# Will this change to a Trainium2 kernel pass its check?

The kernel runs 3 model parts in a row (whispe, codegen350, persimmon) on the 8 cores of one Trainium2 chip. It is written with Tile and Bass and kept as a source tree under src/, which a build step joins into one file. The check builds it, runs it in the instruction-level simulator with the race detector on, and compares the outputs with a reference. The source before the change passes.

## The change

~~~diff
--- a/src/common/ffn.py
+++ b/src/common/ffn.py
@@ -23,17 +23,14 @@
             own = hid[:, m, :].rearrange("p (j s t) -> p s j t", s=8, t=SLICE)
             emit(m, own, at[i].rearrange("p (s j t) -> p s j t", s=8, t=SLICE))
 def down_tile(k, name, bank, pairs, j, out):
-    wide = out.shape[1] // 512
-    ps = k.banks.f32(name, bank, wide)
-    for n in range(wide):
+    for n in range(out.shape[1] // 512):
+        ps, at = k.banks.f32(name, bank + n), slice(512 * n, 512 * (n + 1))
         for i, (left, right) in enumerate(pairs):
             k.nc.tensor.matmul(
-                ps[:, n, :], lhsT=left[:, PARTS * j : PARTS * (j + 1)], rhs=right[:, 512 * n : 512 * (n + 1)],
-                start=i == 0, stop=i == len(pairs) - 1,
+                ps[:, 0, :], lhsT=left[:, PARTS * j : PARTS * (j + 1)], rhs=right[:, at], start=i == 0, stop=i == len(pairs) - 1
             )
-        at = slice(512 * n, 512 * (n + 1))
         if n % 2:
-            k.nc.scalar.copy(out=out[:, at], in_=ps[:, n, :])
+            k.nc.scalar.copy(out=out[:, at], in_=ps[:, 0, :])
         else:
-            k.nc.vector.tensor_copy(out=out[:, at], in_=ps[:, n, :])
+            k.nc.vector.tensor_copy(out=out[:, at], in_=ps[:, 0, :])
 
--- a/src/schedule.py
+++ b/src/schedule.py
@@ -38,7 +38,8 @@
     w_norm.load(k)
     w_qkv.load(k)
     k.stream.run(w_plan.LOADS + c_plan.LOADS)
-    k.local_rows(k.take("w.xl"), k.ins["whispe_x"], w.TILES)
+    k.nc.gpsimd.memset(k.take("w.xl")[w.MINE :, :], 0.0)
+    k.local_rows(k["w.xl"], k.ins["whispe_x"], w.TILES)
     w_attend.prepare(k)
     for one in (w_out.load, w_up.load, w_hand.load, c_rotary.load, c_norm.load, c_up.load, c_hand.load):
         one(k)
@@ -50,9 +51,11 @@
     k.stream.run(p_plan.UP_LOADS)
     w_attend.run(k)
     c_rotary.tables(k)
-    w_out.run(k, w.LEAD, 2, "e.h0")
-    w_out.run(k, w.TRAIL, 0, "e.h1")
+    w_out.project(k, w.LEAD, 2)
+    w_out.hand_on(k, w.LEAD, 0, "e.h0", "w.hl0")
+    w_out.project(k, w.TRAIL, 2)
     w_up.run(k, w.LEAD, "e.h0", 4, 2)
+    w_out.hand_on(k, w.TRAIL, 0, "e.h1", "w.hl1")
     k.stream.run(p_plan.DOWN_LOADS)
     w_down.run(k, LEAD, (0, 2, 4, 6))
     w_up.run(k, w.TRAIL, "e.h1", 0, 4)
--- a/src/whispe/out_proj.py
+++ b/src/whispe/out_proj.py
@@ -2,26 +2,27 @@
 from src.common.norms import normalize
 from src.common.params import add_row, columns, row
 from src.common.transpose import BLOCKS, turn_rows
-from src.common.types import ALU
 def load(k):
     row(k, "w.bo", k.ins["whispe_b_o"])
     columns(k, "w.gm", k.ins["whispe_g_m"], BLOCKS)
     columns(k, "w.bm", k.ins["whispe_b_m"], BLOCKS)
-def run(k, rows, bank, landing):
-    nc, wo, n = k.nc, k["w.wo"], rows.stop - rows.start
-    for name in ("w.x1", "w.z", "w.hl"):
-        if name not in k.live:
-            k.take(name)
-    mixg, x1 = mixed(k, rows.start, rows.stop), k["w.x1"]
-    ps = k.banks.f32("w_out", bank, 2)
+def project(k, rows, bank):
+    nc, wo, mixg = k.nc, k["w.wo"], mixed(k, rows.start, rows.stop)
+    k.live[f"w.sum{rows.start}"] = ps = k.banks.f32("w_out", bank, 2)
     for half in range(2):
         cols, out = slice(512 * half, 512 * (half + 1)), ps[rows, half, :]
         add_row(k, out, "w.bo", cols, start=True, stop=False)
+        nc.tensor.matmul(out, lhsT=k.consts.ident[:, rows], rhs=k["w.xl"][:, cols], start=False, stop=False)
         for r in range(8):
             nc.tensor.matmul(out, lhsT=mixg[:, r, :], rhs=wo[:, r, cols], start=False, stop=r == 7)
-    nc.vector.tensor_tensor(out=x1[rows, :], in0=ps[rows].rearrange("p a b -> p (a b)"), in1=k["w.xl"][rows, :], op=ALU.add)
-    normalize(k, k["w.z"], x1, rows)
-    hl = k["w.hl"][:, :, rows]
-    turn_rows(k, "w_turn2", bank, hl, k["w.z"], rows)
-    k.exchange.gather(hidden(k, landing, n), hl, "R p b c -> S p R b c")
+def hand_on(k, rows, bank, landing, hl):
+    for name in ("w.x1", "w.z", hl):
+        if name not in k.live:
+            k.take(name)
+    rows_ps = k[f"w.sum{rows.start}"][:].rearrange("p a b -> p (a b)")
+    normalize(k, k["w.z"], rows_ps, rows)
+    k.nc.scalar.copy(out=k["w.x1"][rows, :], in_=rows_ps[rows])
+    turn_rows(k, "w_turn2", bank, k[hl][:], k["w.z"], rows)
+    flat = "p r b c -> p r (b c)"
+    k.exchange.gather(hidden(k, landing, rows.stop - rows.start).rearrange(flat), k[hl][:].rearrange("p b c -> p (b c)"))
 
--- a/src/whispe/plan.py
+++ b/src/whispe/plan.py
@@ -16,7 +16,7 @@
 ]
 WORK = [
     Buffer("w.x", (128, 6, 1024), BF16, "start", "w.norm"),
-    Buffer("w.xl", (96, 1024), BF16, "start", "w.out"),
+    Buffer("w.xl", (128, 1024), BF16, "start", "w.out"),
     Buffer("w.junk", (128, 1024), BF16, "start", "w.norm"),
     Buffer("w.h", (128, 8, 768), BF16, "w.norm", "w.attend"),
     Buffer("w.q", (128, 2, 768), BF16, "start", "w.attend"),
@@ -26,7 +26,8 @@
     Buffer("w.mix", (128, 768), BF16, "w.attend", "w.out"),
     Buffer("w.x1", (96, 1024), F32, "w.out", "w.late"),
     Buffer("w.z", (96, 1024), BF16, "w.out", "w.out"),
-    Buffer("w.hl", (128, 8, 96), BF16, "w.out", "w.up"),
+    Buffer("w.hl0", (128, 8, 64), BF16, "w.out", "w.late"),
+    Buffer("w.hl1", (128, 8, 32), BF16, "w.out", "w.late"),
     Buffer("w.hid", (128, 4, 768), BF16, "w.up", "w.late"),
     Buffer("w.part", (128, 6, 1024), BF16, "w.down", "w.late"),
     Buffer("w.y", (96, 1024), BF16, "w.hand", "c.late"),
~~~

## Review

Which stages run between the moved calls in the schedule?

~~~text
$ cat -n src/schedule.py | sed -n '1,80p'
1	from src.codegen350 import attend as c_attend
2	from src.codegen350 import config as c
3	from src.codegen350 import down as c_down
4	from src.codegen350 import ffn_up as c_up
5	from src.codegen350 import hand_over as c_hand
6	from src.codegen350 import norm_in as c_norm
7	from src.codegen350 import plan as c_plan
8	from src.codegen350 import qkv as c_qkv
9	from src.codegen350 import rotary as c_rotary
10	from src.common import landing
11	from src.common.norms import EXP_SET
12	from src.persimmon import down as p_down
13	from src.persimmon import ffn_up as p_up
14	from src.persimmon import finish as p_finish
15	from src.persimmon import norm_in as p_norm
16	from src.persimmon import plan as p_plan
17	from src.whispe import attend as w_attend
18	from src.whispe import config as w
19	from src.whispe import ffn_down as w_down
20	from src.whispe import ffn_up as w_up
21	from src.whispe import hand_over as w_hand
22	from src.whispe import norm_in as w_norm
23	from src.whispe import out_proj as w_out
24	from src.whispe import plan as w_plan
25	from src.whispe import qkv as w_qkv
26	STAGES = (
27	    "start", "w.norm", "w.qkv", "w.attend", "w.out", "w.up", "w.down", "w.hand", "c.norm", "w.late", "c.qkv",
28	    "c.attend", "c.up", "c.down", "c.hand", "p.norm", "c.late", "p.up", "p.down", "p.finish", "end",
29	)
30	LEAD, TRAIL = range(4), range(4, 6)
31	C_LEAD, C_TRAIL = range(2, 4), range(2)
32	def shards():
33	    return {**w_plan.SHARDS, **c_plan.SHARDS, **p_plan.SHARDS}
34	def buffers(tables):
35	    weights = [*w_plan.WEIGHTS, *c_plan.WEIGHTS, *p_plan.WEIGHTS]
36	    return [*tables, *landing.BUFFERS, *weights, *w_plan.WORK, *c_plan.WORK, *p_plan.WORK]
37	def load(k):
38	    w_norm.load(k)
39	    w_qkv.load(k)
40	    k.stream.run(w_plan.LOADS + c_plan.LOADS)
41	    k.local_rows(k.take("w.xl"), k.ins["whispe_x"], w.TILES)
42	    w_attend.prepare(k)
43	    for one in (w_out.load, w_up.load, w_hand.load, c_rotary.load, c_norm.load, c_up.load, c_hand.load):
44	        one(k)
45	    for one in (p_norm.load, p_up.load, p_finish.load):
46	        one(k)
47	    k.consts.late()
48	def run(k):
49	    w_norm.run(k, w_qkv.Projections(k).step)
50	    k.stream.run(p_plan.UP_LOADS)
51	    w_attend.run(k)
52	    c_rotary.tables(k)
53	    w_out.run(k, w.LEAD, 2, "e.h0")
54	    w_out.run(k, w.TRAIL, 0, "e.h1")
55	    w_up.run(k, w.LEAD, "e.h0", 4, 2)
56	    k.stream.run(p_plan.DOWN_LOADS)
57	    w_down.run(k, LEAD, (0, 2, 4, 6))
58	    w_up.run(k, w.TRAIL, "e.h1", 0, 4)
59	    w_hand.run(k, w.LEAD, LEAD, 2)
60	    w_down.run(k, TRAIL, (4, 6))
61	    k.nc.scalar.preload_act_table_set(EXP_SET)
62	    c_norm.run(k, 0)
63	    w_hand.run(k, w.TRAIL, TRAIL, 2)
64	    c_attend.prepare(k)
65	    c_qkv.run(k, 4)
66	    w_hand.to_rank0(k, w.LEAD, LEAD)
67	    w_hand.to_rank0(k, w.TRAIL, TRAIL)
68	    c_attend.maxima(k, 1)
69	    c_attend.run(k, 1)
70	    c_up.run(k, c.LEAD, 2)
71	    c_down.run(k, C_LEAD, (4, 6))
72	    k.nc.scalar.preload_act_table_set(EXP_SET)
73	    c_attend.maxima(k, 0)
74	    c_attend.run(k, 0)
75	    c_hand.run(k, c.LEAD, C_LEAD, 2)
76	    c_up.run(k, c.TRAIL, 0)
77	    k.nc.scalar.preload_act_table_set(EXP_SET)
78	    p_norm.run(k, 2)
79	    c_down.run(k, C_TRAIL, (4, 6))
80	    c_hand.run(k, c.TRAIL, C_TRAIL, 2)
~~~

The schedule shows w_up.run for LEAD with the arguments 4, 2 at line 55, which in the change stands between w_out.project and w_out.hand_on of TRAIL; the trailing sum is on bank 2. Which files exist under src?

~~~text
$ wc -l src/*
    1 src/NAME
  206 src/build.py
   29 src/codegen350/attend.py
    7 src/codegen350/config.py
   11 src/codegen350/down.py
   14 src/codegen350/ffn_up.py
   16 src/codegen350/hand_over.py
   13 src/codegen350/norm_in.py
   42 src/codegen350/plan.py
   22 src/codegen350/qkv.py
   26 src/codegen350/rotary.py
   42 src/common/arena.py
   85 src/common/attention.py
   11 src/common/banks.py
   40 src/common/consts.py
   14 src/common/exchange.py
   38 src/common/ffn.py
   17 src/common/finish.py
   25 src/common/kit.py
   23 src/common/landing.py
   40 src/common/norms.py
   22 src/common/params.py
   21 src/common/stream.py
   14 src/common/transpose.py
   11 src/common/types.py
   32 src/main.py
    6 src/persimmon/config.py
   12 src/persimmon/down.py
   32 src/persimmon/ffn_up.py
   17 src/persimmon/finish.py
   14 src/persimmon/norm_in.py
   27 src/persimmon/plan.py
   85 src/schedule.py
   55 src/whispe/attend.py
    6 src/whispe/config.py
   12 src/whispe/ffn_down.py
   15 src/whispe/ffn_up.py
   16 src/whispe/hand_over.py
   50 src/whispe/norm_in.py
   26 src/whispe/out_proj.py
   41 src/whispe/plan.py
   35 src/whispe/qkv.py
 1271 total
~~~

The schedule does not show how the arguments 4 and 2 given at line 55 are used. Which banks does the Whispe up-projection claim, and with what tile names?

~~~text
$ cat -n src/whispe/ffn_up.py | sed -n '1,60p'
1	from src.common.ffn import scale_block, up
2	from src.common.landing import hidden
3	from src.common.params import tall_columns
4	from src.common.types import ACT
5	from src.whispe.config import HIDDEN
6	def load(k):
7	    tall_columns(k, "w.bup", k.ins["whispe_b_up"], HIDDEN // 128)
8	def run(k, rows, landing, bank, group):
9	    if "w.hid" not in k.live:
10	        k.take("w.hid")
11	    h = hidden(k, landing, rows.stop - rows.start)
12	    def emit(m, out, pre):
13	        k.nc.scalar.activation(out=out, in_=pre, func=ACT.Gelu_apprx_tanh, bias=k["w.bup"][:, m : m + 1])
14	    positions = k["w.hid"][:, :, 8 * rows.start : 8 * rows.stop]
15	    up(k, "w_up", h, k["w.wup"], positions, bank, group, emit, lambda kb: scale_block(k, h, kb, k["w.gm"], k["w.bm"]))
~~~

The listing gave the files of src, and src/whispe/ffn_up.py line 15 passes bank 4 and group 2 to up in src/common/ffn.py. Which banks does up take with bank 4 and group 2, and how did down_tile hold its banks?

~~~text
$ cat -n src/common/ffn.py | sed -n '1,38p'
1	from src.common.types import ALU, PARTS, SLICE
2	def scale_block(k, h, kb, gain, bias):
3	    at = h[:, :, kb, :]
4	    k.nc.vector.tensor_scalar(
5	        out=at, in0=at, scalar1=gain[:, kb : kb + 1], scalar2=bias[:, kb : kb + 1], op0=ALU.mult, op1=ALU.add
6	    )
7	def up(k, name, h, w, hid, bank, group, emit, before=None):
8	    blocks, rows = h.shape[2], h.shape[3]
9	    n = 8 * rows
10	    per = 512 // n
11	    for first in range(0, hid.shape[1], group):
12	        ps = k.banks.f32(name, bank + first // per, group // per)
13	        at = [ps[:, i // per, n * (i % per) : n * (i % per + 1)] for i in range(group)]
14	        for kb in range(blocks):
15	            if before and first == 0:
16	                before(kb)
17	            for i, m in enumerate(range(first, first + group)):
18	                k.nc.tensor.matmul(
19	                    at[i], lhsT=w[:, kb, PARTS * m : PARTS * (m + 1)], rhs=h[:, :, kb, :],
20	                    start=kb == 0 and i % per == 0, stop=kb == blocks - 1, skip_group_check=per > 1,
21	                )
22	        for i, m in enumerate(range(first, first + group)):
23	            own = hid[:, m, :].rearrange("p (j s t) -> p s j t", s=8, t=SLICE)
24	            emit(m, own, at[i].rearrange("p (s j t) -> p s j t", s=8, t=SLICE))
25	def down_tile(k, name, bank, pairs, j, out):
26	    wide = out.shape[1] // 512
27	    ps = k.banks.f32(name, bank, wide)
28	    for n in range(wide):
29	        for i, (left, right) in enumerate(pairs):
30	            k.nc.tensor.matmul(
31	                ps[:, n, :], lhsT=left[:, PARTS * j : PARTS * (j + 1)], rhs=right[:, 512 * n : 512 * (n + 1)],
32	                start=i == 0, stop=i == len(pairs) - 1,
33	            )
34	        at = slice(512 * n, 512 * (n + 1))
35	        if n % 2:
36	            k.nc.scalar.copy(out=out[:, at], in_=ps[:, n, :])
37	        else:
38	            k.nc.vector.tensor_copy(out=out[:, at], in_=ps[:, n, :])
~~~

With n = 8 x 64 = 512 for LEAD, per is 1 and up would take banks 4, 5 and then 6, 7 if the rows of LEAD are 64 and the hidden blocks 4; bank pairs depend on k.banks. How does banks.py place tiles in PSUM?

~~~text
$ cat -n src/common/banks.py | sed -n '1,11p'
1	from src.common.types import BF16, F32, PARTS
2	BANK = 2048
3	WIDE = 512
4	class Banks:
5	    def __init__(self, pool):
6	        self.pool = pool
7	    def f32(self, name, bank, count=1, parts=PARTS):
8	        assert 0 <= bank and bank + count <= 8
9	        return self.pool.tile([parts, count, WIDE], F32, offset=bank * BANK, name=name)
10	    def bf16(self, name, bank, shape):
11	        return self.pool.tile(list(shape), BF16, offset=bank * BANK, name=name)
~~~

The buffers w.hl0, w.hl1 and the widened w.xl in the change are placed by an arena. How does arena.py pick offsets?

~~~text
$ cat -n src/common/arena.py | sed -n '1,42p'
1	from dataclasses import dataclass
2	from concourse import mybir
3	ALIGN = 64
4	LIMIT = 190 * 1024
5	@dataclass(frozen=True)
6	class Buffer:
7	    name: str
8	    shape: tuple
9	    dtype: object
10	    born: str
11	    dies: str
12	    @property
13	    def size(self):
14	        n = 4 if self.dtype == mybir.dt.float32 else 2
15	        for d in self.shape[1:]:
16	            n *= d
17	        return -(-n // ALIGN) * ALIGN
18	def pack(buffers, stages):
19	    at = {s: i for i, s in enumerate(stages)}
20	    placed, where = [], {}
21	    for b in buffers:
22	        lo, hi = at[b.born], at[b.dies]
23	        assert lo <= hi, f"{b.name} dies before it is born"
24	        busy = sorted((o, o + s) for o, s, l, h in placed if l <= hi and lo <= h)
25	        spot = 0
26	        for start, end in busy:
27	            if start - spot >= b.size:
28	                break
29	            spot = max(spot, end)
30	        assert spot + b.size <= LIMIT, f"{b.name}: no room at {spot} for {b.size} bytes"
31	        assert b.name not in where, f"{b.name} is listed twice"
32	        placed.append((spot, b.size, lo, hi))
33	        where[b.name] = spot
34	    return where
35	class Arena:
36	    def __init__(self, pool, buffers, stages):
37	        self.pool = pool
38	        self.buffers = {b.name: b for b in buffers}
39	        self.where = pack(buffers, stages)
40	    def take(self, name):
41	        b = self.buffers[name]
42	        return self.pool.tile(list(b.shape), b.dtype, offset=self.where[name], name=name.replace(".", "_"))
~~~

Banks are manual offsets in one pool, and pack shares bytes by stage intervals. What do lines 1 to 41 of the Whispe plan give for births, deaths and sizes?

~~~text
$ cat -n src/whispe/plan.py | sed -n '1,41p'
1	from src.common.arena import Buffer
2	from src.common.stream import Load, blocked, tall, whole
3	from src.common.types import AXES, BF16, F32
4	SHARDS = {
5	    "whispe_w_q": (None, AXES), "whispe_w_k": (None, AXES), "whispe_w_v": (None, AXES),
6	    "whispe_b_q": (AXES,), "whispe_b_k": (AXES,), "whispe_b_v": (AXES,),
7	    "whispe_w_up": (None, AXES), "whispe_b_up": (AXES,), "whispe_w_down": (AXES, None),
8	}
9	WEIGHTS = [
10	    Buffer("w.wq", (128, 8, 128), BF16, "start", "w.qkv"),
11	    Buffer("w.wk", (128, 8, 128), BF16, "start", "w.qkv"),
12	    Buffer("w.wv", (128, 8, 128), BF16, "start", "w.attend"),
13	    Buffer("w.wo", (128, 8, 1024), BF16, "start", "w.out"),
14	    Buffer("w.wup", (128, 8, 512), BF16, "start", "w.late"),
15	    Buffer("w.wdn", (128, 4, 1024), BF16, "start", "w.late"),
16	]
17	WORK = [
18	    Buffer("w.x", (128, 6, 1024), BF16, "start", "w.norm"),
19	    Buffer("w.xl", (96, 1024), BF16, "start", "w.out"),
20	    Buffer("w.junk", (128, 1024), BF16, "start", "w.norm"),
21	    Buffer("w.h", (128, 8, 768), BF16, "w.norm", "w.attend"),
22	    Buffer("w.q", (128, 2, 768), BF16, "start", "w.attend"),
23	    Buffer("w.k", (128, 2, 768), BF16, "start", "w.attend"),
24	    Buffer("w.v", (128, 2, 6, 128), BF16, "start", "w.attend"),
25	    Buffer("w.p", (128, 2, 2, 6, 256), BF16, "w.attend", "w.attend"),
26	    Buffer("w.mix", (128, 768), BF16, "w.attend", "w.out"),
27	    Buffer("w.x1", (96, 1024), F32, "w.out", "w.late"),
28	    Buffer("w.z", (96, 1024), BF16, "w.out", "w.out"),
29	    Buffer("w.hl", (128, 8, 96), BF16, "w.out", "w.up"),
30	    Buffer("w.hid", (128, 4, 768), BF16, "w.up", "w.late"),
31	    Buffer("w.part", (128, 6, 1024), BF16, "w.down", "w.late"),
32	    Buffer("w.y", (96, 1024), BF16, "w.hand", "c.late"),
33	]
34	LOADS = [
35	    Load("w.wk", whole, blocked("whispe_w_k")),
36	    Load("w.wq", whole, blocked("whispe_w_q")),
37	    Load("w.wv", whole, blocked("whispe_w_v")),
38	    Load("w.wo", whole, tall("whispe_w_o")),
39	    Load("w.wup", whole, blocked("whispe_w_up")),
40	    Load("w.wdn", whole, tall("whispe_w_down")),
41	]
~~~

The change drops the spec of gather and flattens both sides. What does exchange.gather do by default, and how does it use its semaphores?

~~~text
$ cat -n src/common/exchange.py | sed -n '1,14p'
1	from src.common.types import CORES, GROUP
2	class Exchange:
3	    def __init__(self, kit, handle):
4	        self.kit, self.handle, self.left = kit, handle, list(handle.sems)
5	    def _send(self, dst, src, **how):
6	        sem = self.left.pop(0)
7	        inc = self.handle.remote_dma_broadcast_einops(dst, src, remote_sem=sem, **how)
8	        self.handle.wait_inc(sem, inc, acquire=[dst])
9	    def gather(self, dst, src, pattern="R p c -> S p R c"):
10	        self._send(dst, src, repeat=pattern)
11	    def scatter(self, dst, src, pattern):
12	        self._send(dst, src, rearrange=pattern)
13	def open_exchange(tc, landings, sends):
14	    return tc.collective(replica_groups=GROUP, shared_outs=landings, sems=sends)
~~~

The plan ends w.z at w.out, while the change writes w.z for TRAIL after w_up.run has taken w.hid, born at w.up. The packing of w.z against w.hid needs the weights of the third model, placed ahead of w.z. Which buffers does the persimmon plan give, with births and deaths?

~~~text
$ cat -n src/persimmon/plan.py | sed -n '1,27p'
1	from src.common.arena import Buffer
2	from src.common.stream import Load, whole
3	from src.common.types import AXES, BF16, F32
4	SHARDS = {"persimmon_w_up": (None, AXES), "persimmon_b_up": (AXES,), "persimmon_w_down": (AXES, None)}
5	WEIGHTS = [
6	    *(Buffer(f"p.wup{i}", (128, 4, 1024), BF16, "w.qkv", "p.up") for i in range(4)),
7	    *(Buffer(f"p.wdn{i}", (128, 2, 2048), BF16, "w.up", "p.down") for i in range(4)),
8	]
9	WORK = [
10	    Buffer("p.z", (64, 1024), BF16, "p.norm", "p.norm"),
11	    Buffer("p.zl", (128, 8, 32), BF16, "p.norm", "p.up"),
12	    Buffer("p.h", (128, 16, 256), BF16, "p.up", "p.up"),
13	    Buffer("p.relu", (128, 2, 256), F32, "p.up", "p.up"),
14	    Buffer("p.hid", (128, 8, 256), BF16, "p.up", "p.down"),
15	    Buffer("p.part", (128, 2, 2048), BF16, "p.down", "p.finish"),
16	    Buffer("p.y", (64, 2048), BF16, "p.finish", "p.finish"),
17	]
18	def _up(i):
19	    half, first = i // 2, 4 * (i % 2)
20	    def source(ins):
21	        rows = ins["persimmon_w_up"].rearrange("(h p k) n -> h p k n", h=2, k=8)
22	        return rows[half][:, first : first + 4, :]
23	    return Load(f"p.wup{i}", whole, source)
24	def _down(i):
25	    return Load(f"p.wdn{i}", whole, lambda ins: ins["persimmon_w_down"].rearrange("(m p) n -> p m n", p=128)[:, 2 * i : 2 * i + 2, :])
26	UP_LOADS = [_up(i) for i in range(4)]
27	DOWN_LOADS = [_down(i) for i in range(4)]
~~~

The change replaces w.hl by two tiles and moves users of w.z, w.hid, w.x1 and w.xl. Which lines over the whole of src use these names, and does any reader of w.hl remain outside out_proj.py?

~~~text
$ grep -rnE 'w\.(hl|z|xl|x1|hid|part|sum)\b|w_z|MINE|down_tile' src
src/schedule.py:41:    k.local_rows(k.take("w.xl"), k.ins["whispe_x"], w.TILES)
src/common/ffn.py:25:def down_tile(k, name, bank, pairs, j, out):
src/whispe/ffn_down.py:1:from src.common.ffn import down_tile
src/whispe/ffn_down.py:4:    if "w.part" not in k.live:
src/whispe/ffn_down.py:5:        k.take("w.part")
src/whispe/ffn_down.py:6:    part = k["w.part"]
src/whispe/ffn_down.py:7:    pairs = [(k["w.hid"][:, m, :], k["w.wdn"][:, m, :]) for m in range(4)]
src/whispe/ffn_down.py:9:        down_tile(k, "w_down", banks[n % len(banks)], pairs, j, part[:, j, :])
src/whispe/ffn_up.py:9:    if "w.hid" not in k.live:
src/whispe/ffn_up.py:10:        k.take("w.hid")
src/whispe/ffn_up.py:14:    positions = k["w.hid"][:, :, 8 * rows.start : 8 * rows.stop]
src/whispe/config.py:6:MINE = 96
src/whispe/hand_over.py:13:        out=k["w.y"][rows, :], in0=ps[rows].rearrange("p a b -> p (a b)"), in1=k["w.x1"][rows, :], op=ALU.add
src/whispe/plan.py:19:    Buffer("w.xl", (96, 1024), BF16, "start", "w.out"),
src/whispe/plan.py:27:    Buffer("w.x1", (96, 1024), F32, "w.out", "w.late"),
src/whispe/plan.py:28:    Buffer("w.z", (96, 1024), BF16, "w.out", "w.out"),
src/whispe/plan.py:29:    Buffer("w.hl", (128, 8, 96), BF16, "w.out", "w.up"),
src/whispe/plan.py:30:    Buffer("w.hid", (128, 4, 768), BF16, "w.up", "w.late"),
src/whispe/plan.py:31:    Buffer("w.part", (128, 6, 1024), BF16, "w.down", "w.late"),
src/whispe/out_proj.py:12:    for name in ("w.x1", "w.z", "w.hl"):
src/whispe/out_proj.py:15:    mixg, x1 = mixed(k, rows.start, rows.stop), k["w.x1"]
src/whispe/out_proj.py:22:    nc.vector.tensor_tensor(out=x1[rows, :], in0=ps[rows].rearrange("p a b -> p (a b)"), in1=k["w.xl"][rows, :], op=ALU.add)
src/whispe/out_proj.py:23:    normalize(k, k["w.z"], x1, rows)
src/whispe/out_proj.py:24:    hl = k["w.hl"][:, :, rows]
src/whispe/out_proj.py:25:    turn_rows(k, "w_turn2", bank, hl, k["w.z"], rows)
src/persimmon/down.py:1:from src.common.ffn import down_tile
src/persimmon/down.py:10:            down_tile(k, "p_down", 4 + 2 * half if j == 0 else 2 * half, pairs, j, part[:, j, cols])
src/codegen350/down.py:1:from src.common.ffn import down_tile
src/codegen350/down.py:9:        down_tile(k, "c_down", banks[n], pairs, j, part[:, j, :])
src/codegen350/config.py:3:MINE = slice(0, 64)
src/codegen350/norm_in.py:1:from src.codegen350.config import MINE
src/codegen350/norm_in.py:11:    normalize(k, z, k["w.y"], MINE)
src/codegen350/norm_in.py:12:    turn_rows(k, "c_turn", bank, hl[:], z, MINE)
~~~

The grep over src shows no w.hl outside out_proj.py and plan.py, and MINE is 96. The load queues are still open: w.xl is loaded with sync and weights by the stream. On which engine does stream.py issue loads, and where does it take the tiles?

~~~text
$ cat -n src/common/stream.py | sed -n '1,21p'
1	from dataclasses import dataclass
2	@dataclass(frozen=True)
3	class Load:
4	    buffer: str
5	    view: object
6	    source: object
7	class Stream:
8	    def __init__(self, kit):
9	        self.kit = kit
10	    def run(self, loads):
11	        k = self.kit
12	        for one in loads:
13	            if one.buffer not in k.live:
14	                k.take(one.buffer)
15	            k.nc.sync.dma_start(out=one.view(k[one.buffer]), in_=one.source(k.ins))
16	def blocked(name):
17	    return lambda ins: ins[name].rearrange("(p k) n -> p k n", k=8)
18	def tall(name):
19	    return lambda ins: ins[name].rearrange("(m p) n -> p m n", p=128)
20	def whole(t):
21	    return t[:]
~~~

Loads run on sync and take tiles in program order, so p.wdn0 at relative bytes 0 to 8191 is taken after w.z at 1536 to 3583 is last used. Which lines of src send with gather or scatter, which define LEAD and TRAIL, and which claim PSUM banks?

~~~text
$ grep -rnE 'exchange\.|LEAD, TRAIL|LEAD =|^(LEAD|TRAIL)|banks\.(f32|bf16)' src
src/schedule.py:30:LEAD, TRAIL = range(4), range(4, 6)
src/common/transpose.py:7:    ps = k.banks.f32(name, bank)
src/common/transpose.py:12:    ps = k.banks.f32("warm", bank)
src/common/finish.py:4:    k.exchange.scatter(got, part, "R (S t) c -> S (R t) c")
src/common/finish.py:13:    k.exchange.gather(box[:, at, :], rows, "R p c -> S R p c")
src/common/attention.py:23:        ps = k.banks.f32(f"{self.tag}_s", self._next("s"), self.wide)
src/common/attention.py:35:        ps = k.banks.f32(f"{self.tag}_row", self.banks["row"])
src/common/attention.py:44:        ps = k.banks.f32(f"{self.tag}_st", self._next("st"))
src/common/attention.py:63:        ps = k.banks.f32(f"{self.tag}_av", self.banks["av"])
src/common/ffn.py:12:        ps = k.banks.f32(name, bank + first // per, group // per)
src/common/ffn.py:27:    ps = k.banks.f32(name, bank, wide)
src/whispe/config.py:4:LEAD = slice(0, 64)
src/whispe/config.py:5:TRAIL = slice(64, 96)
src/whispe/norm_in.py:29:    ps = k.banks.f32("w_turn", 4 + fb % 4)
src/whispe/hand_over.py:10:    ps = k.banks.f32("w_sum", bank, 2)
src/whispe/out_proj.py:16:    ps = k.banks.f32("w_out", bank, 2)
src/whispe/out_proj.py:26:    k.exchange.gather(hidden(k, landing, n), hl, "R p b c -> S p R b c")
src/whispe/attend.py:22:    k.exchange.scatter(mixed(k, rows.start, rows.stop), src, "R p (S c) -> S p R c")
src/whispe/qkv.py:15:                self.ps[x] = k.banks.f32(f"w_{x}", half + 2 * i)
src/whispe/qkv.py:26:    ps = k.banks.f32("w_v", bank)
src/persimmon/ffn_up.py:17:        ps = k.banks.f32("p_up", first // 2, 2)
src/persimmon/norm_in.py:14:    k.exchange.gather(hidden(k, "e.h1", 32).rearrange("p r b c -> p r (b c)"), zl[:].rearrange("p b c -> p (b c)"))
src/persimmon/finish.py:10:    ps = k.banks.f32("p_sum", 4, 4)
src/codegen350/config.py:4:LEAD = slice(32, 64)
src/codegen350/config.py:5:TRAIL = slice(0, 32)
src/codegen350/norm_in.py:13:    k.exchange.gather(hidden(k, "e.h0", 64).rearrange("p r b c -> p r (b c)"), hl[:].rearrange("p b c -> p (b c)"))
src/codegen350/hand_over.py:10:    ps = k.banks.f32("c_sum", bank, 2)
src/codegen350/rotary.py:14:        ps = k.banks.bf16("c_angle", 6 + i, [PARTS, TILES, PARTS])
src/codegen350/rotary.py:20:    ps = k.banks.f32("c_swap", bank)
src/codegen350/qkv.py:8:    ps = [k.banks.f32(f"c_{x}", bank + i) for i, x in enumerate("qkv")]
src/codegen350/qkv.py:18:    vt, v = k.banks.bf16("c_vt", bank, [PARTS, TILES, PARTS]), k["c.v"]
~~~

The library's release of a tile at a manual offset stays unread. Does the changed kernel build, run without a race and match the reference?

## Verdict

1. The change adds the residual by an identity matmul, splits the output projection into project and hand_on, moves TRAIL's hand_on behind w_up LEAD, gives each gather its own source tile and splits down_tile by bank.
2. PSUM: the TRAIL sum holds banks 2 and 3. In ffn.py line 12, with n = 8 x 64 = 512, w_up LEAD takes banks 4, 5, 6 and 7. hand_on turns in bank 0, and w_down, which reuses bank 2, follows it.
3. SBUF, relative to the end of the landings: w.z lies at 1536 to 3583 and w.hid at 16384 to 22527, so the late write of w.z misses w.hid. w.hid shares bytes with w.wo, whose last reader, project of TRAIL, comes before it. p.wdn0 at 0 shares with w.z, but DOWN_LOADS follow hand_on.
4. w.xl: MINE is 96 and the memset fills rows 96 to 127, so the 128-row matmul meets zeros there.
5. Exchange: each send pops its own semaphore and the order stays h0, h1. The flattened views match the default pattern, as in codegen350/norm_in.py line 13. e.h0 is sent into again after the sums that need w_up LEAD.
6. w.hl0 and w.hl1 stay reserved until w.late.
7. The release rule of offset tiles was not read and is open, but every overlap worked through here has its last use before the next take. Weighing most, item 3 comes out without a clash, so the kernel likely passes.

Forecast: passes.

## The check

~~~text
tile_stack_whispe_codegen350_persimmon.py: 40 modules, 1108 lines
Relative error of output 0 in the simulator: 3.464e-03
Relative error of output 1 in the simulator: 5.012e-03
Relative error of output 2 in the simulator: 5.866e-03
1 passed
~~~

## What the pass rests on

The check passed with relative errors of 3.464e-03, 5.012e-03 and 5.866e-03 and no race. Left open was how a tile at a manual offset is released. Which lines of tile.py speak of slots, releases or a deadlock of waiting tiles?

~~~text
$ grep -rnE '[Dd]eadlock|last (use|access|reader)|tile slot|offset: int|offset=' lib/concourse/tile.py
(library or docs, not printed)
~~~

Do the stubs of the Rust parts state what taking a tile at an offset waits for, and what a later use of the older tile does?

~~~text
$ grep -rnE 'offset.*(tile|pool|releas)|releas.*(tile|slot)|deadlock.*(slot|tile)' lib/concourse/tile_rust.pyi
(nothing)
~~~

The grep in tile.py did not show the rule for offsets, and the stub gave nothing. Which docs or skill lines describe pool.tile with an offset?

~~~text
$ grep -rnE 'offset=(N|[0-9a-z_]+).*(release|wait|overlap|tile)|overlapping tile|waits for the (release|users)' docs
(library or docs, not printed)
~~~

The grep pointed to docs/trainium-docs/programming-models/02-tile.md line 48, which begins the rule for overlapping tiles. What does it say of the older tile when the newer one is written?

~~~text
$ cat -n docs/trainium-docs/programming-models/02-tile.md | sed -n '46,56p'
(library or docs, not printed)
~~~

Line 48 of 02-tile.md says that the first write of a tile waits for the last use of tiles written earlier on its bytes. Does the held TRAIL sum in banks 4 and 5 block w_up LEAD, which claims banks 4 to 7?

The choice of banks 2 and 3 for w.sum64 keeps the TRAIL sum, which is held across w_up LEAD, clear of the banks 4 to 7 of w_up. In banks 4 and 5, the first w_up matmul would wait for the last use of the sum in hand_on. The scalar engine keeps program order, and its copy of the sum stands behind the Gelu instructions, which wait for those matmuls. That is a cycle, so the build should refuse the kernel with a deadlock.

~~~diff
--- a/src/schedule.py
+++ b/src/schedule.py
@@ -53,7 +53,7 @@
     c_rotary.tables(k)
     w_out.project(k, w.LEAD, 2)
     w_out.hand_on(k, w.LEAD, 0, "e.h0", "w.hl0")
-    w_out.project(k, w.TRAIL, 2)
+    w_out.project(k, w.TRAIL, 4)
     w_up.run(k, w.LEAD, "e.h0", 4, 2)
     w_out.hand_on(k, w.TRAIL, 0, "e.h1", "w.hl1")
     k.stream.run(p_plan.DOWN_LOADS)
~~~

Likely a deadlock at the build: Tile's scheduler should report that the w_up tile in bank 4 waits for the release of the TRAIL sum, whose readers stand behind w_up on the ordered engines.

~~~text
tile_stack_whispe_codegen350_persimmon.py: 40 modules, 1108 lines
E   concourse.bass_interp.DeadlockException: Deadlock detected!
E   Tile p_wdn0_862 (needed by I-863, InstDMACopy from src/common/stream.py:15) is waiting for a slot of tag 'offset=41600 bytes=8192 bufs=1 align_bytes=32' of pool 'arena' (bufs=1); live tiles on the bytes of that tag's free slots: w_z_747.
E   Tile w_up_793 (needed by I-795, InstMatmult from src/common/ffn.py:18) is waiting for a slot of tag 'offset=8192 bytes=4096 bufs=1 align_bytes=32' of pool 'banks' (bufs=1); all of that tag's slots are held by w_out_771.
E   If the tiles on a line above must be live at the same time, raise bufs= for their tag or give some of them another tag.
E   If tiles on the same bytes must be live at the same time, give one of them other bytes, for example with offset= or a larger ring window.
Core 0 deadlocked waiting for tile slot p_wdn0_862 (space=SB, bytes=1048576, tag=Some("offset=41600 bytes=8192 bufs=1 align_bytes=32_arena_95")) in I-863
Core 0 deadlocked waiting for tile slot w_up_793 (space=PSUM, bytes=524288, tag=Some("offset=8192 bytes=4096 bufs=1 align_bytes=32_banks_101")) in I-795
(cores stuck: [0]; every core's waits and its program are in check.log)
1 failed
~~~

## Why

The changed src/schedule.py fills the TRAIL sum, w.sum64, before w_up.run for LEAD and reads it afterwards in hand_on. The sum lies in PSUM banks 2 and 3, clear of w_up's banks 4 to 7, and w_down, which takes bank 2, follows hand_on. With only the sum's bank changed to 4, the build deadlocked: w_up_793 waited for the slot held by w_out_771, while the scalar copy of that sum is written after the Gelu activations that read w_up's matmuls. That run bears out the bank choice; the runs do not isolate the w.xl memset, w.hl0 and w.hl1, or the split of down_tile. In these runs the kernel held where each output-projection sum was read, in program order, before a later tile was written on its banks, and failed where w_up wrote on the TRAIL sum's banks before those reads.

Read before the verdict: src/schedule.py:1-80, src/whispe/ffn_up.py:1-60, src/common/ffn.py:1-38, src/common/banks.py:1-11, src/common/arena.py:1-42, src/whispe/plan.py:1-41, src/common/exchange.py:1-14, src/persimmon/plan.py:1-27, src/common/stream.py:1-21.
